# Will this change to a Trainium2 kernel pass its check?

The kernel runs 3 model parts in a row (jina, sd15, granite350) on the 8 cores of one Trainium2 chip. It is written with Tile and Bass and kept as a source tree under src/, which a build step joins into one file. The check builds it, runs it in the instruction-level simulator with the race detector on, and compares the outputs with a reference. The source before the change passes.

## The change

~~~diff
--- a/src/common/warm.py
+++ b/src/common/warm.py
@@ -1,8 +1,8 @@
 from src.common.section import Section
-def warm(k, bank, n):
+def warm(k, bank, n, at=0):
     ones = k.const.ones
     with Section(k, "warm", ones, bank) as s:
         for _ in range(n):
-            last = k.pe.matmul(bank[:, 0:512], lhsT=ones[:], rhs=ones[:].unsqueeze(1).to_broadcast([128, 4, 128]), start=True, stop=True)
+            last = k.pe.matmul(bank[:, at : at + 512], lhsT=ones[:], rhs=ones[:].unsqueeze(1).to_broadcast([128, 4, 128]), start=True, stop=True)
         s.pe(last)
 
--- a/src/granite/attend.py
+++ b/src/granite/attend.py
@@ -1,51 +1,61 @@
+from types import SimpleNamespace
 from concourse import mybir
 from src.common import mm
 from src.common.section import Section
 from src.granite.config import B, HEADS, KV, PAIRS, SCALE
 ACT, ALU, AX = mybir.ActivationFunctionType, mybir.AluOpType, mybir.AxisListType
 COLS = B * HEADS
-def attend(k):
-    t, ps, c = k.granite, k.ps, k.const
-    scores, new, turned, rows = ps.b7, ps.b6[0:64, 0:COLS], ps.P1[:, 0:512], ps.P1[:, 512:514]
-    mix, sums = ps.P1[:, 0:512].rearrange("p (a i g) -> p a i g", a=2, g=4), ps.P1[0:64, 768:1024]
-    used = (*t.keys, *t.values, t.q2, t.prod, t.st, t.pt, *t.diag, t.low, t.high, t.p_new, t.inv, t.add, t.odd, t.v_new, t.mix, c.eye, c.ones, ps.P1, ps.b6, ps.b7)
-    with Section(k, "g_attend", *used) as s:
-        out = scores[:, 0:512].rearrange("p (a b h) -> p a b h", a=2, b=B)
+def _views(k):
+    ps = k.ps
+    return SimpleNamespace(
+        scores=ps.b7, new=ps.b6[0:64, 0:COLS], turned=ps.P1[:, 0:512], rows=ps.P1[:, 512:514], sums=ps.P1[0:64, 768:1024],
+        mix=ps.P1[:, 0:512].rearrange("p (a i g) -> p a i g", a=2, g=4),
+    )
+def scores(k):
+    t, ps, c, v = k.granite, k.ps, k.const, _views(k)
+    with Section(k, "g_scores", *t.keys, t.q2, t.prod, t.st, *t.diag, t.low, t.high, c.eye, c.ones, ps.P1, ps.b6, ps.b7) as s:
+        out = v.scores[:, 0:512].rearrange("p (a b h) -> p a b h", a=2, b=B)
         for i in range(PAIRS):
             b, h = divmod(i, KV)
             heads = slice(4 * h, 4 * h + 4)
             last = k.pe.matmul(out[:, :, b, heads], lhsT=t.keys[i // 16][:, i % 16, :], rhs=t.q2[:, :, b, heads], start=i == 0, stop=False, skip_group_check=True)
         n = s.pe(last)
         k.act.wait_ge(s.PE, n)
-        a = s.act(k.act.copy(out=t.st[:], in_=scores[:]))
+        a = s.act(k.act.copy(out=t.st[:], in_=v.scores[:]))
         for g in range(2):
-            k.pe.matmul(rows[:, g : g + 1], lhsT=t.prod[:, 128 * g : 128 * g + 128], rhs=c.ones[0:64, 0:1], start=True, stop=True)
-        k.pe.matmul(new, lhsT=c.ones[0:64, 0:64], rhs=t.prod[:], start=True, stop=False, skip_group_check=True)
+            k.pe.matmul(v.rows[:, g : g + 1], lhsT=t.prod[:, 128 * g : 128 * g + 128], rhs=c.ones[0:64, 0:1], start=True, stop=True)
+        k.pe.matmul(v.new, lhsT=c.ones[0:64, 0:64], rhs=t.prod[:], start=True, stop=False, skip_group_check=True)
         k.pe.wait_ge(s.ACT, a)
         for g in range(2):
             for parity in range(2):
                 at = 256 * parity + 128 * g
-                last = mm.turn(k, turned[:, 256 * g + 128 * parity :][:, 0:128], t.st[:, at : at + 128], c.eye[:])
-        _maxima(k, s, s.pe(last), turned, rows)
-        k.pe.wait_ge(s.DVE, s.total[s.DVE])
+                last = mm.turn(k, v.turned[:, 256 * g + 128 * parity :][:, 0:128], t.st[:, at : at + 128], c.eye[:])
+        _maxima(k, s, s.pe(last), v.turned, v.rows)
+def weights(k):
+    t, ps, c, v = k.granite, k.ps, k.const, _views(k)
+    with Section(k, "g_weights", *t.diag, t.pt, t.p_new, c.ones, ps.b6, ps.b7) as s:
         for g in range(2):
             for parity in range(2):
                 at = 256 * parity + 128 * g
-                last = k.pe.matmul(scores[:, at : at + 128], lhsT=c.ones[:], rhs=t.diag[g][:], start=False, stop=True, skip_group_check=True)
+                last = k.pe.matmul(v.scores[:, at : at + 128], lhsT=c.ones[:], rhs=t.diag[g][:], start=False, stop=True, skip_group_check=True)
         n = s.pe(last)
         for g in range(2):
-            last = k.pe.matmul(new[:, 128 * g : 128 * g + 128], lhsT=c.ones[:, 0:64], rhs=t.diag[g][:], start=False, stop=True, skip_group_check=True)
+            last = k.pe.matmul(v.new[:, 128 * g : 128 * g + 128], lhsT=c.ones[:, 0:64], rhs=t.diag[g][:], start=False, stop=True, skip_group_check=True)
         m = s.pe(last)
         k.act.wait_ge(s.PE, n)
-        a = s.act(k.act.activation(out=t.pt[:].rearrange("p a b h -> p (a b h)"), in_=scores[:], func=ACT.Exp, scale=SCALE))
+        a = s.act(k.act.activation(out=t.pt[:].rearrange("p a b h -> p (a b h)"), in_=v.scores[:], func=ACT.Exp, scale=SCALE))
+        s.out(s.ACT, a, t.pt)
         k.act.wait_ge(s.PE, m)
-        p = s.act(k.act.activation(out=t.p_new[:], in_=new, func=ACT.Exp, scale=SCALE))
-        k.pe.wait_ge(s.ACT, a)
-        n = s.pe(mm.acc(k, sums, ((c.ones[:, 0:64], t.pt[:, parity].rearrange("p b h -> p (b h)")) for parity in range(2))))
+        s.act(k.act.activation(out=t.p_new[:], in_=v.new, func=ACT.Exp, scale=SCALE))
+def values(k):
+    t, c, v = k.granite, k.const, _views(k)
+    with Section(k, "g_values", *t.values, t.pt, t.p_new, t.inv, t.add, t.odd, t.v_new, t.mix, c.ones, k.ps.P1) as s:
         for i in range(PAIRS):
             b, h = divmod(i, KV)
-            last = k.pe.matmul(mix[:, :, i], lhsT=t.values[i // 16][:, i % 16, :], rhs=t.pt[:, :, b, 4 * h : 4 * h + 4], start=True, stop=True)
-        _normalize(k, s, n, p, s.pe(last), mix, sums)
+            last = k.pe.matmul(v.mix[:, :, i], lhsT=t.values[i // 16][:, i % 16, :], rhs=t.pt[:, :, b, 4 * h : 4 * h + 4], start=True, stop=True)
+        m = s.pe(last)
+        n = s.pe(mm.acc(k, v.sums, ((c.ones[:, 0:64], t.pt[:, parity].rearrange("p b h -> p (b h)")) for parity in range(2))))
+        _normalize(k, s, n, m, v.mix, v.sums)
 def _maxima(k, s, at, turned, rows):
     t = k.granite
     k.dve.wait_ge(s.PE, at)
@@ -57,21 +67,20 @@
     k.dve.wait_ge(s.DVE, d)
     for g in range(2):
         s.dve(k.dve.tensor_scalar(out=t.diag[g][:], in0=k.const.eye[:], scalar1=t.low[:, g : g + 1], scalar2=None, op0=ALU.mult))
-def _normalize(k, s, n, p, m, mix, sums):
+def _normalize(k, s, n, m, mix, sums):
     t = k.granite
     value = t.v_new[:].rearrange("p b h -> p (b h)").unsqueeze(2).to_broadcast([64, 64, 4])
     quads = lambda ap: ap.rearrange("p (q g) -> p q g", g=4)
-    k.dve.wait_ge(s.ACT, p)
     d = s.dve(k.dve.tensor_tensor(out=quads(t.add[:]), in0=quads(t.p_new[:]), in1=value, op=ALU.mult))
-    k.dve.wait_ge(s.PE, n)
-    e = s.dve(k.dve.tensor_tensor(out=t.p_new[:], in0=t.p_new[:], in1=sums, op=ALU.add))
-    k.dve.wait_ge(s.DVE, e)
-    e = s.dve(k.dve.reciprocal(out=t.inv[:], in_=t.p_new[:]))
     k.act.wait_ge(s.PE, m)
     a = s.act(k.act.copy(out=quads(t.odd[:]), in_=mix[64:128, 1]))
     k.dve.wait_ge(s.PE, m)
+    k.dve.wait_ge(s.DVE, d)
     d = s.dve(k.dve.tensor_tensor(out=quads(t.add[:]), in0=mix[0:64, 0], in1=quads(t.add[:]), op=ALU.add))
-    k.dve.wait_ge(s.DVE, d)
+    k.dve.wait_ge(s.PE, n)
+    e = s.dve(k.dve.tensor_tensor(out=t.inv[:], in0=t.p_new[:], in1=sums, op=ALU.add))
+    k.dve.wait_ge(s.DVE, e)
+    e = s.dve(k.dve.reciprocal(out=t.inv[:], in_=t.inv[:]))
     k.dve.wait_ge(s.ACT, a)
     d = s.dve(k.dve.tensor_tensor(out=t.add[:], in0=t.odd[:], in1=t.add[:], op=ALU.add))
     k.dve.wait_ge(s.DVE, d)
--- a/src/schedule.py
+++ b/src/schedule.py
@@ -34,6 +34,11 @@
         _jina(k)
         _sd15(k)
         _granite(k)
+def _norm(k, job, pair):
+    norm.center(k, job)
+    warm(k, pair, 4, 512)
+    norm.finish(k, job)
+    warm(k, pair, 3, 512)
 def _begin(k):
     name = lambda layer: [n for n, _ in layer]
     t = k.jina
@@ -69,14 +74,14 @@
     crit, rest = t.crit, t.rest
     a, b, c = j_attend.scores, j_attend.turn, j_attend.mix
     u = j_attend.units(crit, 0) + j_attend.units(rest, 3)
-    a(k, u[0], ps.P0), a(k, u[1], ps.P1), a(k, u[2], ps.P0)
-    b(k, u[0]), c(k, u[0]), b(k, u[1]), c(k, u[1]), b(k, u[2]), c(k, u[2])
+    a(k, u[0], ps.P0), a(k, u[1], ps.P1), warm(k, ps.b6, 3), a(k, u[2], ps.P0), warm(k, ps.b6, 2)
+    b(k, u[0]), warm(k, ps.b6, 1), c(k, u[0]), b(k, u[1]), warm(k, ps.b6, 1), c(k, u[1]), b(k, u[2]), warm(k, ps.b6, 1), c(k, u[2])
     exchange.scatter(k, crit.mix_in[:], crit.mix[:])
     j_mixer.own_rows(k)
     s_memory.make(k)
-    a(k, u[3], ps.P0)
+    a(k, u[3], ps.P0), warm(k, ps.P1, 4, 512)
     j_mixer.project(k, crit)
-    norm.layer(k, j_mixer.job(k, crit, "a"))
+    _norm(k, j_mixer.job(k, crit, "a"), ps.P1)
     exchange.gather(k, crit.all[:], crit.x1_b[:].rearrange(FLAT))
     exchange.gather(k, k.sd15.cross[:], k.sd15.pack[:], "side")
     ffn.table(k, ffn.TANH)
@@ -90,13 +95,13 @@
     b(k, u[5]), a(k, u[7], ps.P0), c(k, u[5]), b(k, u[6]), c(k, u[6])
     vectors.make(k, 1, ps.b4)
     j_mixer.total(k, crit)
-    norm.layer(k, j_mixer.job(k, crit, "m"))
+    _norm(k, j_mixer.job(k, crit, "m"), ps.P1)
 def _sd15(k):
     t, ps, rest, crit = k.sd15, k.ps, k.jina.rest, k.jina.crit
     every, sums = t.all[:, :, 0:160], t.sums[:, :, 0:160]
     a, b, c, u = j_attend.scores, j_attend.turn, j_attend.mix, j_attend.units(rest, 3)
     net = j_mixer.net(k, rest)
-    norm.layer(k, s_own.first_job(k, crit.y_t))
+    _norm(k, s_own.first_job(k, crit.y_t), ps.P1)
     exchange.gather(k, every, t.h[:].rearrange(FLAT))
     b(k, u[4]), c(k, u[4]), a(k, u[5], ps.P0)
     s_own.residual(k, crit.y_t)
@@ -113,7 +118,7 @@
     exchange.gather(k, rest.all[:], rest.x1_b[:].rearrange(FLAT), "side")
     g_load.weights(k, "o", t.sums)
     s_cross.total(k)
-    norm.layer(k, s_cross.job(k, "c"))
+    _norm(k, s_cross.job(k, "c"), ps.P1)
     ffn.table(k, ffn.TANH)
     s_cross.add_bias(k, "sd15_b_co")
     s_cross.scores(k)
@@ -123,7 +128,7 @@
     ffn.table(k, ffn.LOGS)
     s_cross.project(k)
     g_keys.rotation(k)
-    norm.layer(k, s_cross.job(k, "m"))
+    _norm(k, s_cross.job(k, "m"), ps.P1)
     exchange.gather(k, every, t.h[:].rearrange(FLAT))
     ffn.table(k, ffn.TANH)
     s_cross.add_bias(k, "sd15_b_down")
@@ -149,7 +154,11 @@
     g_project.project(k)
     for i in range(3, 8):
         g_keys.turn(k, i)
-    g_attend.attend(k)
+    g_attend.scores(k)
+    warm(k, ps.P0, 4)
+    g_attend.weights(k)
+    warm(k, ps.P0, 2)
+    g_attend.values(k)
     for m in range(6):
         ffn.part_down(k, net, m)
     exchange.scatter(k, rest.sums[:], rest.all[:], "side")
~~~

## Review

Every matmul and activation of the diff stands in a Section from src.common.section, which the hunk of warm.py imports. How does Section order a tile listed in its arguments, and what do s.pe, s.act, s.dve, s.out and s.total do?

~~~text
$ cat -n src/common/section.py | sed -n '1,60p'
1	class Section:
2	    def __init__(self, k, name, *used):
3	        self.used, self.ended, self.done, self.total = used, [], {}, {}
4	        self.PE, self.ACT, self.DVE, self.POOL = k.sems
5	        self._body = k.tc.tile_critical(name=name, done=self.done)
6	    def __enter__(self):
7	        self._body.__enter__()
8	        return self
9	    def __exit__(self, kind, *rest):
10	        if kind is None:
11	            for sem, n in self.total.items():
12	                self.done.setdefault((sem, n), []).extend(t[:] for t in self.used)
13	        return self._body.__exit__(kind, *rest)
14	    def out(self, sem, count, *tensors):
15	        self.done.setdefault((sem, count), []).extend(t[:] for t in tensors)
16	    def _count(self, sem, inst):
17	        inst.then_inc(sem, 1)
18	        self.total[sem] = self.total.get(sem, 0) + 1
19	        return self.total[sem]
20	    def pe(self, inst):
21	        return self._count(self.PE, inst)
22	    def act(self, inst):
23	        return self._count(self.ACT, inst)
24	    def dve(self, inst):
25	        return self._count(self.DVE, inst)
26	    def pool(self, inst):
27	        return self._count(self.POOL, inst)
~~~

Section.__exit__ (lines 9-13) adds all used tiles under each semaphore's total, and out (14-15) adds a tile under an earlier count; Section itself clears no semaphore. From tile_critical at line 5: where do the libraries define it and its done argument?

~~~text
$ grep -rnE 'tile_critical|_critical\b' lib/concourse
(library or docs, not printed)
~~~

The grep pointed to lib/concourse/tile_rust.pyi lines 849 (the definition) and 1127 (boundary instructions). What does the stub at 849 say of done= and of what entry waits for?

~~~text
$ cat -n lib/concourse/tile_rust.pyi | sed -n '846,925p'
(library or docs, not printed)
~~~

The stub gives the signature alone and does not say what entry waits for or what done= promises. From the same name and argument: which pages in docs/ state the rules of done=, entry waits and semaphore clearing in such a body?

~~~text
$ grep -rnE 'done=|tile_critical|first section|cleared' docs
(library or docs, not printed)
~~~

The grep pointed to docs/trainium-docs/programming-models/02-tile.md lines 118-172. What does done= order: does a section's first access wait for the previous section's listed value, and which kernel waits must remain?

~~~text
$ cat -n docs/trainium-docs/programming-models/02-tile.md | sed -n '116,174p'
(library or docs, not printed)
~~~

02-tile.md 147-157 and 169: with done=, Tile makes each body instruction wait for earlier work on its tensors and counts from entry; the kernel orders the instructions of one body against each other. The hazards are warm overwriting live P0, P1[512:1024] or b6; warm clearing accumulation bits of b6/b7; the shortened _normalize waits; norm.layer's split losing steps. Where are P0, P1 and b6 placed and used?

~~~text
$ grep -rnE '\bP0\b|\bP1\b|\bb6\b|\bb7\b|psum' src
src/schedule.py:52:    warm(k, k.ps.b7, 10)
src/schedule.py:56:    vectors.make(k, 0, k.ps.b7)
src/schedule.py:72:    a(k, u[0], ps.P0), a(k, u[1], ps.P1), a(k, u[2], ps.P0)
src/schedule.py:77:    a(k, u[3], ps.P0)
src/schedule.py:84:    a(k, u[4], ps.P0), a(k, u[5], ps.P1), b(k, u[3]), c(k, u[3]), b(k, u[4]), c(k, u[4]), a(k, u[6], ps.P0)
src/schedule.py:86:    banks = (ps.P1[:, 0:512], 0), (ps.P1[:, 512:1024], 1), (ps.b6[:], 2)
src/schedule.py:87:    ffn.whole(k, j_mixer.net(k, crit), (ps.P1, ps.b6), banks)
src/schedule.py:90:    b(k, u[5]), a(k, u[7], ps.P0), c(k, u[5]), b(k, u[6]), c(k, u[6])
src/schedule.py:101:    b(k, u[4]), c(k, u[4]), a(k, u[5], ps.P0)
src/schedule.py:103:    rows_out.turn(k, crit.y_t, crit.y, 6, 32, ps.P0)
src/schedule.py:133:    ffn.whole(k, s_feed.net(k), (ps.P1, ps.b6, ps.b7), ((ps.b7[:], 0), (ps.P1[:, 0:512], 0), (ps.P1[:, 512:1024], 1)))
src/schedule.py:147:    rows_out.turn(k, k.sd15.y_t, k.sd15.y, 5, 32, ps.P0)
src/schedule.py:160:    ffn.whole(k, g_feed.net(k), (ps.P1, ps.b6, ps.b7), ((ps.b6[:], 0), (ps.b7[:], 0)))
src/schedule.py:165:    rows_out.turn(k, rest.y_t, rest.y, 6, 64, ps.P0)
src/schedule.py:167:    rows_out.turn(k, t.y_t, t.y, 8, 16, ps.P0)
src/common/arena.py:43:            setattr(self.ps, f"P{i}", nc.alloc_psum_tensor(f"P{i}", [128, 2 * BANK], F32))
src/common/arena.py:45:            setattr(self.ps, f"b{i}", nc.alloc_psum_tensor(f"b{i}", [128, BANK], F32))
src/common/ffn.py:49:    banks = (ps.P1[:, 0:512], ps.P1[:, 512:1024], ps.b6[:])
src/common/ffn.py:87:    with Section(k, "ffn_gate", net.every, net.gate, g, q, u, vectors.tile_of(k, f"{net.name}_b_gate"), k.ps.P0) as s:
src/common/ffn.py:88:        gate = k.ps.P0[:, 0:512]
src/jina/mixer.py:8:    return (k.ps.P1, k.ps.b6) if p.part.first == 0 else (k.ps.P0, k.ps.b5)
src/jina/mixer.py:10:    t, bank, eye = k.jina, k.ps.P1, k.const.eye
src/jina/attend.py:68:    bank = k.ps.b5 if u.c == 2 else k.ps.b7
src/jina/qkv.py:7:    with Section(k, "j_turn_x", *t.x, t.x_t, k.const.eye, k.ps.P0, k.ps.P1) as s:
src/jina/qkv.py:11:    used = (t.x_t, t.wq, t.wk, t.wv, t.k_ab, t.k_c, t.q_ab, t.q_c, t.v, k.const.vec[0], ps.P0, ps.P1, ps.b4, ps.b5, ps.b6, ps.b7)
src/jina/qkv.py:17:        bank = (k.ps.P0, k.ps.P1)[i % 2]
src/jina/qkv.py:35:    n = s.pe(_features(k, ps.P0, t.wk, 0, 128, 768))
src/jina/qkv.py:37:    s.dve(k.dve.tensor_scalar(out=t.k_ab[:], in0=ps.P0[:, 0:768], scalar1=col("jina_b_k", 0, 128), scalar2=None, op0=ALU.add))
src/jina/qkv.py:41:    n = s.pe(_features(k, ps.P1, t.wk, 128, 192, 768))
src/jina/qkv.py:43:    s.act(k.act.activation(out=t.k_c[:], in_=ps.P1[0:64, 0:768], func=ACT.Identity, bias=col("jina_b_k", 1, 64)))
src/jina/qkv.py:47:    for i, bank in enumerate((ps.b6, ps.b7, ps.b4)):
src/sd15/cross.py:19:        z=t.x[:], z_b=t.z_b[:], src=(t.x, t.z_b), bank=k.ps.b6, t=t, tiles=TILES, n=ROWS, dim=D, gain=f"sd15_g_{x}",
src/sd15/cross.py:27:    t, bank = k.sd15, k.ps.P1
src/sd15/cross.py:34:    one, two = ps.P1[:, 0:512], ps.P1[:, 512:1024]
src/sd15/cross.py:35:    with Section(k, "s_cross", t.h, t.wcq, t.cross, t.cross_q, t.low, t.neg, t.sum, t.inv, k.const.eye, ps.P1) as s:
src/sd15/cross.py:51:    mix = ps.P1[0:WIDTH, 0 : HEADS * ROWS]
src/sd15/cross.py:52:    with Section(k, "s_cross_values", t.cross, t.cross_mix, t.p, t.pt, *t.diag, ps.P1, ps.b6) as s:
src/sd15/cross.py:54:            last = mm.turn(k, ps.b6[:, 128 * g : 128 * g + 128], t.p[:, g, 0:MEM], t.diag[g][:])
src/sd15/cross.py:57:        a = s.act(k.act.copy(out=t.pt[:, 0], in_=ps.b6[:, 0:256]))
src/sd15/cross.py:65:    t, bank = k.sd15, k.ps.P1
(65 lines in all)
~~~

P1 and the P tiles span two banks (arena.py 43), b tiles one (45); mixer.py 8 picks P1 and b6 when p.part.first == 0, and its line 10 takes P1, beside the new warm calls on P1[512:1024]. From src/jina/mixer.py 7-10: what do own_rows, project, total and job put in P1 or b6, and is any P1 value live across norm?

~~~text
$ cat -n src/jina/mixer.py | sed -n '1,62p'
1	from types import SimpleNamespace
2	from concourse import mybir
3	from src.common import ffn, mm, vectors
4	from src.common.section import Section
5	from src.jina.config import D, EPS, TILES
6	ACT, ALU = mybir.ActivationFunctionType, mybir.AluOpType
7	def banks(k, p):
8	    return (k.ps.P1, k.ps.b6) if p.part.first == 0 else (k.ps.P0, k.ps.b5)
9	def own_rows(k):
10	    t, bank, eye = k.jina, k.ps.P1, k.const.eye
11	    with Section(k, "j_own", t.xo, t.xo_t, bank, eye, k.const.vec[0]) as s:
12	        for m in range(TILES):
13	            last = mm.turn(k, bank[:, 128 * m : 128 * m + 96], t.xo[:, 128 * m : 128 * m + 128], eye[0:96, 0:96])
14	        n = s.pe(last)
15	        k.dve.wait_ge(s.PE, n)
16	        view = bank[:, 0:768].rearrange("p (m r) -> p m r", m=TILES)[:, :, 0:96]
17	        s.dve(k.dve.tensor_tensor(out=t.xo_t[:], in0=view, in1=vectors.columns(k, "jina_b_o", TILES, 96), op=ALU.add))
18	def _added(k, s, p, n, base):
19	    rows = p.part.rows
20	    view = banks(k, p)[0][:, 0 : TILES * rows].rearrange("p (m r) -> p m r", m=TILES)
21	    k.dve.wait_ge(s.PE, n)
22	    for out in (p.z_b, p.z):
23	        d = s.dve(k.dve.tensor_tensor(out=out[:], in0=view, in1=base, op=ALU.add))
24	        s.out(s.DVE, d, out)
25	def project(k, p):
26	    t, rows, half = k.jina, p.part.rows, p.part.half
27	    wide, _ = banks(k, p)
28	    first = 0 if p.part.first == 0 else 32
29	    with Section(k, "j_project", t.wo_ab, t.wo_c, t.xo_t, p.mix_in, wide) as s:
30	        for m in range(TILES):
31	            cols = slice(128 * m, 128 * m + 128)
32	            ab = ((t.wo_ab[:, g, cols], p.mix_in[:, 2 * g : 2 * g + 2, 0:half]) for g in range(4))
33	            c = ((t.wo_c[:, g, cols], p.mix_in[:, 2 * g : 2 * g + 2, half : 2 * half]) for g in range(4))
34	            last = mm.acc(k, wide[:, rows * m : rows * m + rows], (*ab, *c))
35	        _added(k, s, p, s.pe(last), t.xo_t[:, :, first : first + rows])
36	def job(k, p, x):
37	    outs = [(p.x1_b[:], p.x1_b), (p.x1[:], p.x1)] if x == "a" else [(p.y_t[:], p.y_t)]
38	    return SimpleNamespace(
39	        z=p.z[:], z_b=p.z_b[:], src=(p.z, p.z_b), bank=banks(k, p)[1], t=p, tiles=TILES, n=p.part.rows, dim=D,
40	        gain=f"jina_g_{x}", bias=f"jina_b_{x}", eps=EPS, outs=outs,
41	    )
42	def add_bias(k, p):
43	    with Section(k, "j_bias_down", p.x1, k.const.vec[0]) as s:
44	        s.dve(k.dve.tensor_tensor(out=p.x1[:], in0=p.x1[:], in1=vectors.columns(k, "jina_b_down", TILES, p.part.rows), op=ALU.add))
45	def total(k, p):
46	    wide, _ = banks(k, p)
47	    with Section(k, "j_total", p.sums, p.x1, wide, k.const.eye) as s:
48	        _added(k, s, p, s.pe(ffn.total(k, p.sums, wide[:, 0 : TILES * p.part.rows])), p.x1[:])
49	def net(k, p):
50	    t = k.jina
51	    x = p.all[:].rearrange("p r (m i) -> p m r i", m=TILES)
52	    return SimpleNamespace(
53	        name="jina", act="gelu", tiles=TILES, widths=(128, 128, 128), n=8 * p.part.rows, x=lambda f: x[:, f], every=p.all,
54	        gate=t.w_gate, up=t.w_up, down=t.w_down, tmp=p.big, hid=p.hid, out=x,
55	    )
~~~

The diff's new _norm in src/schedule.py calls norm.center and norm.finish. What do these two do, does layer consist of them alone, and does either keep a PSUM value or a wait across the inserted warm?

~~~text
$ cat -n src/common/norm.py | sed -n '1,60p'
1	from concourse import mybir
2	from src.common import mm, vectors
3	from src.common.section import Section
4	ACT, ALU = mybir.ActivationFunctionType, mybir.AluOpType
5	def _sums(k, ps, x, tiles):
6	    return mm.acc(k, ps, ((k.const.ones[:], x[:, m, :]) for m in range(tiles)))
7	def _wide(ap, j):
8	    return ap.unsqueeze(1).to_broadcast([128, j.tiles, j.n])
9	def center(k, j):
10	    t, mean = j.t, j.bank[:, 0 : j.n]
11	    with Section(k, "center", *j.src, t.c, t.w, t.q, j.bank, k.const.ones, vectors.tile_of(k, j.gain)) as s:
12	        p = s.pe(_sums(k, mean, j.z_b, j.tiles))
13	        k.dve.wait_ge(s.PE, p)
14	        d = s.dve(k.dve.scalar_tensor_tensor(out=t.c[:], in0=_wide(mean, j), scalar=-1.0 / j.dim, in1=j.z, op0=ALU.mult, op1=ALU.add))
15	        k.act.wait_ge(s.DVE, d)
16	        s.act(k.act.activation(out=t.q[:], in_=t.c[:], func=ACT.Square))
17	        k.dve.wait_ge(s.DVE, d)
18	        s.dve(k.dve.tensor_tensor(out=t.w[:], in0=t.c[:], in1=vectors.columns(k, j.gain, j.tiles, j.n), op=ALU.mult))
19	def _inverse(k, s, j, at=None):
20	    t, var = j.t, j.bank[:, 0 : j.n]
21	    if at:
22	        k.pe.wait_ge(s.ACT, at)
23	    p = s.pe(_sums(k, var, t.q, j.tiles))
24	    k.act.wait_ge(s.PE, p)
25	    a = s.act(k.act.activation(out=t.r[:, 0], in_=var, func=ACT.Ln, bias=k.const.eps[j.eps][:], scale=1.0 / j.dim))
26	    k.act.wait_ge(s.ACT, a)
27	    return s.act(k.act.activation(out=t.r[:, 1], in_=t.r[:, 0], func=ACT.Exp, scale=-0.5))
28	def finish(k, j):
29	    t = j.t
30	    with Section(k, "finish", t.w, t.q, t.r, t.c, j.bank, k.const.ones, k.const.eps[j.eps], vectors.tile_of(k, j.bias)) as s:
31	        a = _inverse(k, s, j)
32	        k.dve.wait_ge(s.ACT, a)
33	        d = s.dve(k.dve.tensor_tensor(out=t.c[:], in0=t.w[:], in1=_wide(t.r[:, 1], j), op=ALU.mult))
34	        k.dve.wait_ge(s.DVE, d)
35	        for out, tensor in j.outs:
36	            d = s.dve(k.dve.tensor_tensor(out=out, in0=t.c[:], in1=vectors.columns(k, j.bias, j.tiles, j.n), op=ALU.add))
37	            s.out(s.DVE, d, tensor)
38	def layer(k, j):
39	    center(k, j)
40	    finish(k, j)
41	def rms(k, j):
42	    t = j.t
43	    with Section(k, "rms", *j.src, t.w, t.q, t.r, j.bank, k.const.ones, k.const.eps[j.eps], vectors.tile_of(k, j.gain)) as s:
44	        a = s.act(k.act.activation(out=t.q[:], in_=j.z, func=ACT.Square))
45	        d = s.dve(k.dve.tensor_tensor(out=t.w[:], in0=j.z, in1=vectors.columns(k, j.gain, j.tiles, j.n), op=ALU.mult))
46	        a = _inverse(k, s, j, a)
47	        k.dve.wait_ge(s.ACT, a)
48	        k.dve.wait_ge(s.DVE, d)
49	        (out, tensor), = j.outs
50	        d = s.dve(k.dve.tensor_tensor(out=out, in0=t.w[:], in1=_wide(t.r[:, 1], j), op=ALU.mult))
51	        s.out(s.DVE, d, tensor)
~~~

mixer.py 11-17 and 29-35 fill P1 and read it in one Section, job takes b6, and norm.layer is center then finish with nothing between, so P1 there is spent. The other hunk warms b6 between scores, turn and mix: in src/jina/attend.py (line 68 picks b5 or b7), does any unit leave a value in b6 or P1 between these?

~~~text
$ cat -n src/jina/attend.py | sed -n '22,95p'
22	def units(p, first):
23	    return [
24	        SimpleNamespace(p=p, i=i, slot=slot, c=c, b=(first + 3 * i + c) % 3, d=(first + 3 * i + c) % 2)
25	        for i, slot in enumerate(p.part.slots) for c in range(3)
26	    ]
27	def scores(k, u, bank):
28	    t, b = k.jina, u.b
29	    rows = slice(64, 128) if u.c == 1 else slice(0, 64)
30	    q, key = (t.q_c, t.k_c) if u.c == 2 else (t.q_ab, t.k_ab)
31	    both = lambda ap: ap.rearrange("p (a j) -> p a j", a=2)
32	    with Section(k, "j_scores", q, key, t.bias[u.c], t.s[b], t.low[b]) as s:
33	        for lo, hi in ((0, 512), (512, 768)):
34	            last = k.pe.matmul(bank[:, lo:hi], lhsT=q[rows, 128 * u.slot : 128 * u.slot + 128], rhs=key[rows, lo:hi], start=True, stop=True)
35	        n = s.pe(last)
36	        k.dve.wait_ge(s.PE, n)
37	        d = s.dve(k.dve.tensor_tensor_reduce(
38	            out=both(t.s[b][:]), in0=both(bank[:, 0:768]), in1=t.bias[u.c][:, :, window(u.slot)],
39	            scale=-1.0, scalar=3.0e38, op0=ALU.add, op1=ALU.min, accum_out=t.low[b][:],
40	        ))
41	        s.out(s.DVE, d, bank)
42	        k.act.wait_ge(s.DVE, d)
43	        a = s.act(k.act.activation(out=t.p[b][:], in_=t.s[b][:], func=ACT.Exp, bias=t.low[b][:], scale=-1.0, accum_out=t.sum[b][:]))
44	        s.out(s.ACT, a, t.p[b], t.sum[b])
45	def turn(k, u):
46	    t, b, b4, b5, pt, diag = k.jina, u.b, k.ps.b4, k.ps.b5, k.jina.pt[u.d], k.jina.diag[u.d]
47	    with Section(k, "j_turn", pt, t.sum[b], t.inv[b], k.const.eye) as s:
48	        at = lambda j: slice(128 * j, 128 * j + 128)
49	        d = s.dve(k.dve.reciprocal(out=t.inv[b][:], in_=t.sum[b][:]))
50	        k.dve.wait_ge(s.DVE, d)
51	        d = s.dve(k.dve.tensor_scalar(out=diag[:], in0=k.const.eye[:], scalar1=t.inv[b][:], scalar2=None, op0=ALU.mult))
52	        k.pe.wait_ge(s.DVE, d)
53	        for j in range(4):
54	            last = mm.turn(k, b4[:, at(j)], t.p[b][:, at(j)], diag[:])
55	        n = s.pe(last)
56	        k.act.wait_ge(s.PE, n)
57	        a = s.act(k.act.copy(out=pt[:, 0:512], in_=b4[:]))
58	        for j in range(2):
59	            last = mm.turn(k, b5[:, at(j)], t.p[b][:, at(4 + j)], diag[:])
60	        n = s.pe(last)
61	        s.out(s.PE, n, t.p[b], diag)
62	        k.dve.wait_ge(s.PE, n)
63	        d = s.dve(k.dve.tensor_copy(out=pt[:, 512:768], in_=b5[:, 0:256]))
64	        s.out(s.ACT, a, b4)
65	        s.out(s.DVE, d, b5)
66	def mix(k, u):
67	    t, p, pt, half = k.jina, u.p, k.jina.pt[u.d], u.p.part.half
68	    bank = k.ps.b5 if u.c == 2 else k.ps.b7
69	    rows = slice(64, 128) if u.c == 1 else slice(0, 64)
70	    out = bank[0:64, 384:512] if u.c == 2 else bank[rows, 0:128]
71	    with Section(k, "j_mix", t.v, bank, *([k.const.vec[0], p.mix] if u.c else [])) as s:
72	        n = s.pe(mm.acc(k, out, ((t.v[:, j, 64 * u.c : 64 * u.c + 64], pt[:, 128 * j : 128 * j + 128]) for j in range(6))))
73	        s.out(s.PE, n, pt)
74	        if u.c == 0:
75	            return
76	        blocks = 128 // half
77	        dst = p.mix[:, blocks * u.i : blocks * (u.i + 1), :]
78	        split = lambda ap: ap.rearrange("p (s i) -> p s i", i=half)
79	        if u.c == 1:
80	            k.act.wait_ge(s.PE, n)
81	            s.act(k.act.activation(out=dst[:, :, 0:half], in_=split(bank[:, 0:128]), func=ACT.Identity, bias=vectors.column(k, "jina_b_v", 0, 128)))
82	        else:
83	            k.dve.wait_ge(s.PE, n)
84	            bias = vectors.column(k, "jina_b_v", 1, 64)
85	            s.dve(k.dve.tensor_scalar(out=dst[0:64, :, half : 2 * half], in0=split(out), scalar1=bias, scalar2=None, op0=ALU.add))
~~~

In src/jina/attend.py, 43 reads t.s from SBUF, turn uses b4 and b5, mix b5 or b7: no b6 in 27-85, and 41 finishes P0 or P1 for a later use. Among granite hazards, g_keys.turn stands right before g_attend.scores in schedule.py: what do src/granite/keys.py's rotation and turn write, and does prod, v_new or a P tile stay live there?

~~~text
$ cat -n src/granite/keys.py | sed -n '1,50p'
1	import numpy as np
2	from concourse import mybir
3	from src.common import mm, vectors
4	from src.common.section import Section
5	ALU = mybir.AluOpType
6	def turn(k, i):
7	    t, eye, ps = k.granite, k.const.eye, k.ps
8	    past, keys = t.past[i // 2], t.keys[i // 2]
9	    banks, halves = ((ps.P0,), (ps.P0[:, 0:512], ps.P0[:, 512:1024])) if i % 2 == 0 else ((ps.b4, ps.b5), (ps.b4[:], ps.b5[:]))
10	    with Section(k, "g_keys", past, keys, eye, *banks) as s:
11	        for half, bank in enumerate(halves):
12	            first = 8 * (i % 2) + 4 * half
13	            for j in range(4):
14	                last = mm.turn(k, bank[:, 128 * j : 128 * j + 128], past[:, first + j, :], eye[:])
15	            n = s.pe(last)
16	            dst = keys[:, first : first + 4, :].rearrange("p i c -> p (i c)")
17	            if half == 0:
18	                k.act.wait_ge(s.PE, n)
19	                s.act(k.act.copy(out=dst, in_=bank))
20	            else:
21	                k.dve.wait_ge(s.PE, n)
22	                s.dve(k.dve.tensor_copy(out=dst, in_=bank))
23	def shift_table(k):
24	    shift = np.zeros((128, 128), np.float32)
25	    for e in range(128):
26	        shift[e, e + 32 if e % 64 < 32 else e - 32] = 1.0 if e % 64 < 32 else -1.0
27	    table = k.nc.inline_tensor(shift, name="shift_table")
28	    k.stream.load("g_load_shift", [(k.granite.shift, k.granite.shift[:], table[:, :])])
29	def rotation(k):
30	    t, c = k.granite, k.const
31	    cos, sin = (vectors.column(k, f"granite350_{x}") for x in ("cos", "sin"))
32	    with Section(k, "g_rotation", t.rot, t.shift, t.q2, c.eye, c.vec[1]) as s:
33	        d = s.dve(k.dve.tensor_scalar(out=t.shift[:], in0=t.shift[:], scalar1=sin, scalar2=None, op0=ALU.mult))
34	        k.dve.wait_ge(s.DVE, d)
35	        s.dve(k.dve.scalar_tensor_tensor(out=t.rot[:], in0=c.eye[:], scalar=cos, in1=t.shift[:], op0=ALU.mult, op1=ALU.add))
36	        s.dve(k.dve.memset(t.q2[:], 0.0))
~~~

keys.py 9-22 copies P0, b4 and b5 to keys inside its Section, and rotation (29-36) touches no PSUM tile and clears q2, so neither keeps a P tile live; prod and v_new are not shown there. From the diff's _normalize: what size and type has inv, which replaces p_new as the sum, and who writes v_new, p_new and odd in src/granite?

~~~text
$ grep -rnE '\binv\b|p_new|v_new|\bodd\b|\bmix\b|\bP[01]\b|ps\.b[67]' src/granite
src/granite/feed.py:12:    t, bank = k.granite, k.ps.P1
src/granite/feed.py:13:    with Section(k, "g_out", t.wo, t.mix, t.x, bank) as s:
src/granite/feed.py:15:            last = mm.acc(k, bank[:, B * m : B * m + B], ((t.wo[:, f, 128 * m : 128 * m + 128], t.mix[:, f, :]) for f in range(TILES)))
src/granite/feed.py:27:    t, bank = k.granite, k.ps.P1
src/granite/project.py:10:        z=t.x[:], src=(t.x,), bank=k.ps.b6, t=t, tiles=TILES, n=B, dim=D, gain=f"granite350_g_{x}", eps=EPS, outs=[(t.h[:], t.h)]
src/granite/project.py:19:    one, two = ps.P1[:, 0:512], ps.P1[:, 512:1024]
src/granite/project.py:20:    used = (t.h, t.wq, t.wk, t.wv, t.qkv, t.rot, t.q2, t.k_new, t.v_new, t.prod, ps.P1, ps.b6)
src/granite/project.py:30:        m = s.pe(k.pe.matmul(ps.b6[:, 0 : 10 * B], lhsT=t.rot[:], rhs=t.qkv[:, 0:10, :], start=True, stop=True))
src/granite/project.py:38:            act = s.act(k.act.copy(out=pair(t.q2[upper(a), a], 1), in_=heads(ps.b6[upper(1), 0 : 8 * B], 8)))
src/granite/project.py:40:            act = s.act(k.act.copy(out=pair(t.k_new[:], w), in_=heads(ps.b6[upper(w), 8 * B : 10 * B], 2)))
src/granite/project.py:41:            d = s.dve(k.dve.tensor_copy(out=pair(t.v_new[:], w), in_=t.qkv[upper(w), 10:12, :].rearrange("p t b -> p b t")))
src/granite/plan.py:25:    t.q, t.h, t.mix, t.y_t = (r.place(f"g_{x}", [128, TILES, B]) for x in ("q", "h", "mix", "y_t"))
src/granite/plan.py:28:    t.k_new, t.v_new = (r.place(f"g_{x}_new", [64, B, KV], F32) for x in "kv")
src/granite/plan.py:33:    t.p_new, t.inv, t.add, t.odd = (r.place(f"g_{x}", [64, B * HEADS], F32) for x in ("p_new", "inv", "add", "odd"))
src/granite/attend.py:9:    scores, new, turned, rows = ps.b7, ps.b6[0:64, 0:COLS], ps.P1[:, 0:512], ps.P1[:, 512:514]
src/granite/attend.py:10:    mix, sums = ps.P1[:, 0:512].rearrange("p (a i g) -> p a i g", a=2, g=4), ps.P1[0:64, 768:1024]
src/granite/attend.py:11:    used = (*t.keys, *t.values, t.q2, t.prod, t.st, t.pt, *t.diag, t.low, t.high, t.p_new, t.inv, t.add, t.odd, t.v_new, t.mix, c.eye, c.ones, ps.P1, ps.b6, ps.b7)
src/granite/attend.py:42:        p = s.act(k.act.activation(out=t.p_new[:], in_=new, func=ACT.Exp, scale=SCALE))
src/granite/attend.py:47:            last = k.pe.matmul(mix[:, :, i], lhsT=t.values[i // 16][:, i % 16, :], rhs=t.pt[:, :, b, 4 * h : 4 * h + 4], start=True, stop=True)
src/granite/attend.py:48:        _normalize(k, s, n, p, s.pe(last), mix, sums)
src/granite/attend.py:60:def _normalize(k, s, n, p, m, mix, sums):
src/granite/attend.py:62:    value = t.v_new[:].rearrange("p b h -> p (b h)").unsqueeze(2).to_broadcast([64, 64, 4])
src/granite/attend.py:65:    d = s.dve(k.dve.tensor_tensor(out=quads(t.add[:]), in0=quads(t.p_new[:]), in1=value, op=ALU.mult))
src/granite/attend.py:67:    e = s.dve(k.dve.tensor_tensor(out=t.p_new[:], in0=t.p_new[:], in1=sums, op=ALU.add))
src/granite/attend.py:69:    e = s.dve(k.dve.reciprocal(out=t.inv[:], in_=t.p_new[:]))
src/granite/attend.py:71:    a = s.act(k.act.copy(out=quads(t.odd[:]), in_=mix[64:128, 1]))
src/granite/attend.py:73:    d = s.dve(k.dve.tensor_tensor(out=quads(t.add[:]), in0=mix[0:64, 0], in1=quads(t.add[:]), op=ALU.add))
src/granite/attend.py:76:    d = s.dve(k.dve.tensor_tensor(out=t.add[:], in0=t.odd[:], in1=t.add[:], op=ALU.add))
src/granite/attend.py:80:        s.dve(k.dve.tensor_tensor(out=t.mix[64 * w : 64 * w + 64], in0=pick(t.add[:]), in1=pick(t.inv[:]), op=ALU.mult))
src/granite/keys.py:9:    banks, halves = ((ps.P0,), (ps.P0[:, 0:512], ps.P0[:, 512:1024])) if i % 2 == 0 else ((ps.b4, ps.b5), (ps.b4[:], ps.b5[:]))
~~~

plan.py 33 places inv, p_new, add and odd separately, each [64, B * HEADS] F32, so the sum in inv keeps size and type; project.py 41 writes v_new, attend.py 42 p_new, 71 odd. The diff also puts warm on P1[512:1024] inside sd15 norms. Which Sections in src/sd15 use P1, and does a fill there appear apart from its reader?

~~~text
$ grep -rnE 'P1|\bbank\b|Section\(|^def ' src/sd15
src/sd15/cross.py:8:def _added(k, s, y, n):
src/sd15/cross.py:16:def job(k, x):
src/sd15/cross.py:19:        z=t.x[:], z_b=t.z_b[:], src=(t.x, t.z_b), bank=k.ps.b6, t=t, tiles=TILES, n=ROWS, dim=D, gain=f"sd15_g_{x}",
src/sd15/cross.py:22:def add_bias(k, name):
src/sd15/cross.py:24:    with Section(k, "s_bias", t.x, k.const.vec[1]) as s:
src/sd15/cross.py:26:def total(k):
src/sd15/cross.py:27:    t, bank = k.sd15, k.ps.P1
src/sd15/cross.py:28:    with Section(k, "s_total_own", t.sums, t.x, k.const.eye, bank) as s:
src/sd15/cross.py:29:        _added(k, s, bank[:, 0:FLAT], s.pe(ffn.total(k, t.sums[:, :, 0:FLAT], bank[:, 0:FLAT])))
src/sd15/cross.py:30:def _head(ap, h):
src/sd15/cross.py:32:def scores(k):
src/sd15/cross.py:34:    one, two = ps.P1[:, 0:512], ps.P1[:, 512:1024]
src/sd15/cross.py:35:    with Section(k, "s_cross", t.h, t.wcq, t.cross, t.cross_q, t.low, t.neg, t.sum, t.inv, k.const.eye, ps.P1) as s:
src/sd15/cross.py:49:def values(k):
src/sd15/cross.py:51:    mix = ps.P1[0:WIDTH, 0 : HEADS * ROWS]
src/sd15/cross.py:52:    with Section(k, "s_cross_values", t.cross, t.cross_mix, t.p, t.pt, *t.diag, ps.P1, ps.b6) as s:
src/sd15/cross.py:64:def project(k):
src/sd15/cross.py:65:    t, bank = k.sd15, k.ps.P1
src/sd15/cross.py:66:    with Section(k, "s_project", t.wco, t.cross_mix, t.x, bank) as s:
src/sd15/cross.py:68:            last = mm.acc(k, bank[:, ROWS * m : ROWS * m + ROWS], ((t.wco[:, h, 128 * m : 128 * m + 128], t.cross_mix[:, ROWS * h : ROWS * h + ROWS]) for h in range(HEADS)))
src/sd15/cross.py:69:        _added(k, s, bank[:, 0:FLAT], s.pe(last))
src/sd15/feed.py:8:def net(k):
src/sd15/feed.py:15:def total(k):
src/sd15/feed.py:16:    t, bank = k.sd15, k.ps.P1
src/sd15/feed.py:17:    with Section(k, "s_total", t.sums, t.x, t.y_t, k.const.eye, bank) as s:
src/sd15/feed.py:18:        n = s.pe(ffn.total(k, t.sums[:, :, 0:FLAT], bank[:, 0:FLAT]))
src/sd15/feed.py:20:        s.dve(k.dve.tensor_tensor(out=t.y_t[:], in0=bank[:, 0:FLAT].rearrange("p (m r) -> p m r", m=TILES), in1=t.x[:], op=ALU.add))
src/sd15/plan.py:4:def place(arena, jina):
src/sd15/plan.py:21:def _attention(t, r):
src/sd15/plan.py:26:def _rows(t, r):
src/sd15/memory.py:4:def make(k):
src/sd15/memory.py:6:    with Section(k, "s_memory", t.mem, t.mem_t, t.wck, t.wcv, t.pack, eye, wide, b4) as s:
src/sd15/own.py:7:def first_job(k, y0):
src/sd15/own.py:11:        z=rows, z_b=rows, src=(y0,), bank=k.ps.b6, t=t, tiles=TILES, n=ROWS, dim=D, gain="sd15_g_a", bias="sd15_b_a", eps=EPS,
src/sd15/own.py:14:def residual(k, y0):
src/sd15/own.py:16:    with Section(k, "s_residual", y0, t.x, k.const.vec[1]) as s:
src/sd15/own.py:18:def _every(k):
src/sd15/own.py:20:def scores(k):
src/sd15/own.py:22:    used = (t.all, t.wq, t.wk, t.wv, t.qk, t.v_t, t.low, t.neg, t.sum, t.inv, k.const.eye, ps.P1, ps.b6)
src/sd15/own.py:23:    one, two = ps.P1[:, 0:512], ps.P1[:, 512:1024]
(55 lines in all)
~~~

The cross.py and feed.py lines shown fill P1 and take the result in the same Section (29, 66-69, 17-20), and the norm banks there are b6 (cross.py 19, own.py 11). The list stopped at own.py 23 of 55 matches, so the rest of own.py stays unread. The open question is whether the changed kernel agrees with the reference and runs free of races.

## Verdict

1. The change splits attend into three Sections, inserts warm matmuls, and reorders _normalize.
2. Ordering across the split: _maxima's DVE total guarded diag by an explicit wait. Now section.py 9-13 lists diag, P1, b6 and b7 at the totals; 02-tile.md 153 adds the waits at later accesses. p_new and pt are listed in g_weights, which replaces waits p and a. The early s.out for pt is harmless: the totals list it too (147).
3. Accumulation in b6 and b7 continues across the split. The warm between uses P0, a separate tile (arena.py 43-45), so neither data nor written bits there change.
4. P0 content: keys.py 9-22 copies it out within its Section.
5. _normalize: the in-place add now waits on d; the sum goes to inv, a separate F32 tile of p_new's size (plan.py 33); reciprocal waits on e. The DVE count reaches the final wait only after inv. mix and sums lie in different banks, with PE waits m and n.
6. b6 in jina: attend.py 27-85 uses b4, b5, b7 and the passed P tile.
7. P1[512:1024] around norms: mixer.py 11-35 and cross.py 28-29, 66-69 consume P1 within one Section; norm.py 9-40 uses j.bank, b6, and layer is exactly center, finish.
8. Still open: _maxima's body and the rest of own.py were not read; a failure there is unlikely. The weightiest risk, step 2, comes out ordered.

Forecast: passes.

## The check

~~~text
tile_stack_jina_sd15_granite350.py: 35 modules, 1440 lines
Relative error of output 0 in the simulator: 3.980e-03
Relative error of output 1 in the simulator: 7.099e-03
Relative error of output 2 in the simulator: 7.398e-03
1 passed
~~~

## What the pass rests on

The run passed with three output errors of at most 7.398e-03, so the changed kernel agrees with the reference. In values the diff puts the sums matmuls behind mix, so the mix count m no longer covers sums and the count n does. The question is whether the wait on n alone orders DVE's read of sums behind PE.

In g_values the change issues the sums matmuls after the mix matmuls, so m is reached before sums is written. The wait of DVE on s.PE at n guards the read of sums in P1[0:64,768:1024] by the addition into t.inv. With done=, Tile leaves the order of one body's instructions against each other to the kernel, and the waits on m and d say nothing of the later matmuls. Without the wait on n, PE's write and DVE's read of sums have no order, so the race detector should likely report a RaceCondition on P1.

~~~diff
--- a/src/granite/attend.py
+++ b/src/granite/attend.py
@@ -77,7 +77,6 @@
     k.dve.wait_ge(s.PE, m)
     k.dve.wait_ge(s.DVE, d)
     d = s.dve(k.dve.tensor_tensor(out=quads(t.add[:]), in0=mix[0:64, 0], in1=quads(t.add[:]), op=ALU.add))
-    k.dve.wait_ge(s.PE, n)
     e = s.dve(k.dve.tensor_tensor(out=t.inv[:], in0=t.p_new[:], in1=sums, op=ALU.add))
     k.dve.wait_ge(s.DVE, e)
     e = s.dve(k.dve.reciprocal(out=t.inv[:], in_=t.inv[:]))
~~~

The build should accept the kernel, and the simulator's race detector should stop the run with a RaceCondition on P1 between a PE matmul write of sums and the DVE addition that reads it.

~~~text
tile_stack_jina_sd15_granite350.py: 35 modules, 1439 lines
E   concourse.bass_interp.WorkerRaceCondition: Worker process crashed during simulation: 1 (exit code 1), 2 (exit code 1), 3 (exit code 1), 4 (exit code 1), 5 (exit code 1), 6 (exit code 1), 7 (exit code 1), 8 (exit code 1)
E   Worker 1 raised bass_rust.PsumBankConflict: PSUM bank conflict (core 0): DVE READ(P1) and the earlier PE WRITE(P1) both use PSUM bank 3, partitions 0-31, and nothing orders them: the earlier instruction is PE instruction #1096 and engine DVE is only synchronized with PE instructions through #1094. Two engines may not access one 2048-byte PSUM bank within the same 32-partition quadrant at the same time, reads included and whether or not their bytes overlap (here partitions 0-63 on PE and 0-63 on DVE): the bank is one single-ported RAM per partition and the hardware does not arbitrate. On trn2 the NEFF runs to completion and NRT reports TRAINIUM_NC_ERROR_TYPE_PSUM_COLLISION (NRT_EXEC_COMPLETED_WITH_ERR, code 1004), a colliding read can return corrupted data and a colliding Activation or DVE write is mostly dropped; measured for every pairing of a PE write, an Activation read or write and a DVE read or write in one block, clean across quadrants and across banks. Order the two with a semaphore wait, or put them on different banks. (neuron-cc's scheduler fences such pairs, in a pass c
E   Prior Instruction I-2628 :  PE Matmult out=[dt.float32@P1_set+768:[[1024, 64], [1, 256]]] in=[dt.bfloat16@timed_kernel/g_pt_266_set+256:[[512, 128], [1, 256]], dt.bfloat16@timed_kernel/ones_95_set:[[128, 128], [1, 64]]] start_tensor_calc=False stop_tensor_calc=True tile_size=(128, 64) tile_position=(0, 0)  update:S[pe_count]++1 layer=timed_kernel
E   Current Instruction I-2635 : DVE TensorTensor out=[dt.float32@timed_kernel/g_inv_272_set:[[256, 64], [1, 256]]] in=[dt.float32@timed_kernel/g_p_new_271_set:[[256, 64], [1, 256]], dt.float32@P1_set+768:[[1024, 64], [1, 256]]] op=AluOpType.add  update:S[dve_count]++1 layer=timed_kernel
E   Prior WRITE AP: PhysicalAccessPattern(ap=[[1024, 64], [1, 256]], offset=768, dtype=dt.float32, dynamic_ap_info=None, memref='P1', memsetref='P1_set', shape_register=None, bass_ap=None)
E   Current READ AP: PhysicalAccessPattern(ap=[[1024, 64], [1, 256]], offset=768, dtype=dt.float32, dynamic_ap_info=None, memref='P1', memsetref='P1_set', shape_register=None, bass_ap=None)
E   Prior Instruction Traceback:
E     File "test_sim_stack_jina_sd15_granite350.py", line 1161, in test_tile_stack_jina_sd15_granite350
E       _rtest()
E     File "test_sim_stack_jina_sd15_granite350.py", line 867, in test_tile_stack_jina_sd15_granite350
E       _ret = tile_stack_jina_sd15_granite350_kernel(tc, ins, outs)
E     File "src/main.py:8, in tile_stack_jina_sd15_granite350_kernel
E       schedule__run(tc, ins, outs)
E     File "src/schedule.py:36, in schedule__run
E       schedule___granite(k)
E     File "src/schedule.py:161, in schedule___granite
E       granite_attend__values(k)
E     File "src/granite/attend.py:57, in granite_attend__values
E       n = s.pe(common_mm__acc(k, v.sums, ((c.ones[:, 0:64], t.pt[:, parity].rearrange("p b h -> p (b h)")) for parity in range(2))))
E     File "src/common/mm.py:4, in common_mm__acc
E       last = k.pe.matmul(out, lhsT=a, rhs=b, start=i == 0, stop=i == len(pairs) - 1)
E   Current Instruction Traceback:
E     File "test_sim_stack_jina_sd15_granite350.py", line 1161, in test_tile_stack_jina_sd15_granite350
E       _rtest()
E     File "test_sim_stack_jina_sd15_granite350.py", line 867, in test_tile_stack_jina_sd15_granite350
E       _ret = tile_stack_jina_sd15_granite350_kernel(tc, ins, outs)
E     File "src/main.py:8, in tile_stack_jina_sd15_granite350_kernel
E       schedule__run(tc, ins, outs)
E     File "src/schedule.py:36, in schedule__run
E       schedule___granite(k)
E     File "src/schedule.py:161, in schedule___granite
E       granite_attend__values(k)
E     File "src/granite/attend.py:58, in granite_attend__values
E       granite_attend___normalize(k, s, n, m, v.mix, v.sums)
E     File "src/granite/attend.py:80, in granite_attend___normalize
E       e = s.dve(k.dve.tensor_tensor(out=t.inv[:], in0=t.p_new[:], in1=sums, op=granite_attend__ALU.add))
E   (The other workers' errors are in this exception's `raised`, and on stderr.)
1 failed
~~~

## Why

In src/granite/attend.py, g_values now issues the sums matmuls after the mix matmuls, so count m on the PE semaphore no longer covers sums. In _normalize, DVE waits for m before reading mix and for n before adding sums, in P1[0:64,768:1024], into inv. The changed kernel passed; without the wait for n it failed at that addition: worker 1 raised PsumBankConflict on bank 3, with DVE synchronized with PE only through #1094 while the write was #1096. The runs do not isolate the split into three Sections or the warm matmuls.

Before the change and in the version that passed, DVE's read of sums stood behind a wait for the sums matmuls' own count n, and with that wait removed from the passing version the run failed.

Read before the verdict: src/common/section.py:1-60, lib/concourse/tile_rust.pyi:846-925, docs/trainium-docs/programming-models/02-tile.md:116-174, src/jina/mixer.py:1-62, src/common/norm.py:1-60, src/jina/attend.py:22-95, src/granite/keys.py:1-50.
